# Will this change to a Trainium2 kernel pass its check?

The kernel runs 3 model parts in a row (ast, owsm, falcon3) on the 8 cores of one Trainium2 chip. It is written with Tile and Bass and kept as a source tree under src/, which a build step joins into one file. The check builds it, runs it in the instruction-level simulator with the race detector on, and compares the outputs with a reference. The source before the change passes.

## The change

~~~diff
--- a/src/owsm/config.py
+++ b/src/owsm/config.py
@@ -4,7 +4,7 @@
 GRANTS = (7.4, 6.0, 1.8, 1.3)
 EXCHANGES = ["gather_oa", "gather_ob", "edges", "scatter_o", "oh", "op"]
 TURN_BANKS, UNIT_BANKS, GATE_BANKS, UNIT_TURN_BANKS, BIAS_BANK, ROW_BANK = (4, 5), (2, 3), (0, 1), (6, 7), 7, 6
-CONV_BANKS, LOC_BANKS, ATT_BANKS, MERGE_BANKS = (0, 1), (2, 3), (4, 5), ((6, 7), (0, 1))
+CONV_BANKS, LOC_BANKS, ATT_BANKS, MERGE_BANKS = (0, 1), (2, 3), (0, 1), (6, 7)
 FLIP_BANKS = (2, 3)
 SUM_BANKS, TOTAL_BANKS, UP_BANKS, WARM_BANK = (2, 3), (4, 5), (0, 1, 6, 7), 4
 WARM_NORM, WARM_MLP = 8, 6
--- a/src/owsm/layer.py
+++ b/src/owsm/layer.py
@@ -20,6 +20,7 @@
     return arrived, extended[0], kept
 def branches(s, arrived, extended, kept, made):
     loc = local.run(s, extended, made)
-    att = output.run(s, arrived)
-    return mlp.run(s, merge.run(s, att, loc, kept))
+    both = merge.Merge(s, kept)
+    both.local(loc)
+    return mlp.run(s, both.attention(output.run(s, arrived)))
 
--- a/src/owsm/merge.py
+++ b/src/owsm/merge.py
@@ -1,43 +1,49 @@
+from concourse import mybir
 from src.common.arena import T
 from src.common.tokens import Product, Total
 from src.owsm.config import D, KT, MERGE_BANKS, MERGE_TAPS, SUM_BANKS, TOTAL_BANKS
-ORDER = (1, 0)
-def run(s, att, loc, kept):
-    nc, a = s.nc, s.a
-    ready = {0: att, 1: loc}
-    copied = {}
-    for h in ORDER:
-        s.pe.wait(*ready[h])
-        for b, k0, n in ((MERGE_BANKS[h][0], 0, 6), (MERGE_BANKS[h][1], 6, 2)):
+ALU = mybir.AluOpType
+LAST = 4
+class Merge:
+    def __init__(self, s, kept):
+        self.s, y = s, s.a["y_bf"]
+        self.total = Total(s, TOTAL_BANKS, D // 2)
+        s.pe.wait(*kept)
+        self.total.start("b_merge", [(y, 0, 0, 512)], [(y, 512, 0, 256), (y, 0, 256, 256)])
+        self.product = None
+    def convolve(self, f0, ready):
+        s, nc, a, marks = self.s, self.s.nc, self.s.a, []
+        s.pe.wait(*ready)
+        for i, b in enumerate(MERGE_BANKS):
             s.free.take(s.pe, of=[b])
-            for k in range(k0, k0 + n):
-                f = 8 * h + k
-                out = a.bank(b, T * n)[:, T * (k - k0):T * (k - k0) + T]
-                nc.tensor.matmul(out, a["ident"][:], a["pair"][:, f, 1:T + 1], start=True, stop=False)
+            f = f0 + 4 * i
+            out = a.bank(b, 4 * T).rearrange("p (k t) -> p k t", t=T)
+            for k in range(4):
                 for j in range(MERGE_TAPS):
-                    mm = nc.tensor.matmul(out, a["mtaps"][:, MERGE_TAPS * f + j, :], a["pair"][:, f, j:j + T], start=False, stop=j == MERGE_TAPS - 1)
-            mark = s.pe.step(mm)
-            line, copy = (s.dve, nc.vector.tensor_copy) if n == 6 else (s.act, nc.scalar.copy)
-            line.wait(mark)
-            done = line.step(copy(a["merged"][:, 8 * h + k0:8 * h + k0 + n, :].rearrange("p k t -> p (k t)"), a.bank(b, T * n)))
-            s.free.give(b, done)
-            copied |= {8 * h + k: done for k in range(k0, k0 + n)}
-    total, y = Total(s, TOTAL_BANKS, D // 2), a["y_bf"]
-    s.pe.wait(*kept)
-    total.start("b_merge", [(y, 0, 0, 512)], [(y, 512, 0, 256), (y, 0, 256, 256)])
-    product, order = Product(s, SUM_BANKS, KT), [8 * h + k for h in ORDER for k in range(8)]
-    def add(k, **how):
-        return product.add(lambda lo, n: s.stream.get(f"merge{k // 4}")[:, k % 4, lo:lo + n], a["merged"][:, k, :], **how)
-    for i, k in enumerate(order[:12]):
-        s.pe.wait(copied[k])
-        mm = add(k)
-        if k % 4 == 3:
-            s.stream.done(f"merge{k // 4}", s.pe.step(mm))
-    for b in range(2):
-        for k in order[12:]:
-            s.pe.wait(copied[k])
-            add(k, last=k == order[-1], halves=(b,))
-    s.stream.done(f"merge{order[-1] // 4}", product.marks[1])
-    total.turn("yt", product.copy("yt"), last=True)
-    return total
+                    mm = nc.tensor.matmul(out[:, k, :], a["mtaps"][:, MERGE_TAPS * (f + k) + j, :], a["pair"][:, f + k, j:j + T], start=j == 0, stop=j == MERGE_TAPS - 1)
+            s.dve.wait(s.pe.step(mm), *ready)
+            marks += [s.dve.step(nc.vector.tensor_tensor(a["merged"][:, f:f + 4, :], out, a["pair"][:, f:f + 4, 1:T + 1], ALU.add))] * 4
+            s.free.give(b, marks[-1])
+        return marks
+    def add(self, k, marks, **how):
+        self.s.pe.wait(marks[k % 8])
+        w = self.s.stream.get(f"merge{k // 4}")
+        mm = self.product.add(lambda lo, n: w[:, k % 4, lo:lo + n], self.s.a["merged"][:, k, :], **how)
+        if k % 4 == 3 and not how:
+            self.s.stream.done(f"merge{k // 4}", self.s.pe.step(mm))
+    def local(self, ready):
+        marks = self.convolve(KT, ready)
+        self.product = Product(self.s, SUM_BANKS, KT)
+        for k in range(KT, 2 * KT):
+            self.add(k, marks)
+    def attention(self, ready):
+        marks = self.convolve(0, ready)
+        for k in range(KT - LAST):
+            self.add(k, marks)
+        for b in range(2):
+            for k in range(KT - LAST, KT):
+                self.add(k, marks, last=k == KT - 1, halves=(b,))
+        self.s.stream.done("merge1", self.product.marks[1])
+        self.total.turn("yt", self.product.copy("yt"), last=True)
+        return self.total
 
--- a/src/owsm/plan.py
+++ b/src/owsm/plan.py
@@ -7,7 +7,7 @@
 def pieces(ins):
     qkv = [((ALL, i), ins["owsm_w_" + n][:, :].rearrange("(k p) n -> p k n", p=128)) for i, n in enumerate("qkv")]
     return ([Piece("oqkv", [128, 3, 8, 128], qkv, late=True)] + matrix(ins, "in", "in", 256, range(4)) + matrix(ins, "out", "out", 512, range(2))
-            + matrix(ins, "oo", "o", 512, range(2)) + matrix(ins, "merge", "merge", 512, (2, 3, 0, 1)) + matrix(ins, "mup", "mup", 512, range(2))
+            + matrix(ins, "merge", "merge", 512, (2, 3)) + matrix(ins, "oo", "o", 512, range(2)) + matrix(ins, "merge", "merge", 512, (0, 1)) + matrix(ins, "mup", "mup", 512, range(2))
             + matrix(ins, "mdown", "mdown", 512, range(2)))
 def rows(ins):
     out, r = [], 8
~~~

## Review

The diff reorders the merge weight pieces in src/owsm/plan.py: merge 2 and 3 now stand ahead of oo, and merge 0 and 1 after it. What does plan.py declare around that hunk, and through which class are the pieces streamed?

~~~text
$ cat -n src/owsm/plan.py | sed -n '1,60p'
1	from src.common.stream import Piece, by_rows
2	from src.owsm.config import MERGE_TAPS, TAPS
3	ALL = slice(None)
4	def matrix(ins, name, key, rows, order):
5	    src = ins["owsm_w_" + key]
6	    return [by_rows(f"{name}{i}", src[rows * i:rows * i + rows, :]) for i in order]
7	def pieces(ins):
8	    qkv = [((ALL, i), ins["owsm_w_" + n][:, :].rearrange("(k p) n -> p k n", p=128)) for i, n in enumerate("qkv")]
9	    return ([Piece("oqkv", [128, 3, 8, 128], qkv, late=True)] + matrix(ins, "in", "in", 256, range(4)) + matrix(ins, "out", "out", 512, range(2))
10	            + matrix(ins, "oo", "o", 512, range(2)) + matrix(ins, "merge", "merge", 512, (2, 3, 0, 1)) + matrix(ins, "mup", "mup", 512, range(2))
11	            + matrix(ins, "mdown", "mdown", 512, range(2)))
12	def rows(ins):
13	    out, r = [], 8
14	    for n in ("in", "mup", "o", "out", "merge", "mdown"):
15	        src = ins["owsm_b_" + n][:].rearrange("(r f) -> r f", f=1024)
16	        out.append((r, ["b_" + n], src.shape[0], src, 0))
17	        r += src.shape[0]
18	    return out
19	def projection_rows(ins):
20	    return [(2, ["b_" + n], 1, ins["owsm_b_" + n][:].rearrange("(r f) -> r f", r=1), 128 * i) for i, n in enumerate("qkv")]
21	def columns(ins):
22	    return [([n], ins["owsm_" + n][:].rearrange("(k f) -> k f", f=128)) for n in ("g_a", "b_a", "g_g", "b_g", "g_s", "b_s", "g_m", "b_m")]
23	BIAS16 = ("b_a", 8)
24	def taps(ins):
25	    return [([f"tap{j}" for j in range(TAPS)], ins["owsm_taps"][:, :].rearrange("j (k f) -> (j k) f", f=128))]
26	def merge_taps(ins):
27	    return [([f"mtap{j}" for j in range(MERGE_TAPS)], ins["owsm_merge_taps"][:, :].rearrange("j (k f) -> (j k) f", f=128))]
~~~

Lines 7-11 of plan.py build an ordered list of Piece objects, and line 1 imports Piece and by_rows from src/common/stream.py. How does stream.py place each piece, and must get and done follow the list order?

~~~text
$ cat -n src/common/stream.py | sed -n '1,75p'
1	import math
2	from src.common import arena
3	from src.common.order import Loads
4	LANES, SHORT = 6, 2048
5	class Piece:
6	    def __init__(self, name, shape, parts, late=False):
7	        self.name, self.shape, self.parts, self.late = name, shape, parts, late
8	        self.bytes = arena.size(shape, arena.BF)
9	def by_rows(name, src):
10	    k = src.shape[0] // 128
11	    return Piece(name, [128, k, src.shape[1]], [((slice(None), j), src[128 * j:128 * j + 128, :]) for j in range(k)])
12	class Stream:
13	    def __init__(self, tc, sp, pe, touch, pieces):
14	        self.nc, self.sp, self.pe, self.touch, self.pieces = tc.nc, sp, pe, touch, pieces
15	        self.lanes, self.turn = [Loads(tc, f"lane{i}") for i in range(LANES)], 0
16	        self.index = {p.name: i for i, p in enumerate(pieces)}
17	        self.limit, self.at, self.gates, self.marks, self.used, self.tile, self.landed = 0, 0, [], {}, [], {}, {}
18	        at, live, self.todo = arena.RING, [], []
19	        for i, p in enumerate(pieces):
20	            if at + p.bytes > arena.END:
21	                at = arena.RING
22	            p.at, at = at, at + p.bytes
23	            p.need = max((j + 1 for j, q in live if q.at < p.at + p.bytes and p.at < q.at + q.bytes), default=0)
24	            live = [(j, q) for j, q in live if j >= p.need] + [(i, p)]
25	            for where, src in p.parts:
26	                self.todo.append((p, where, src, 2 * math.prod(src.shape)))
27	        self.todo.reverse()
28	    def allow(self, last):
29	        behind = self.index[last] + 1
30	        self.limit = self.at + sum(n for p, _, _, n in self.todo if self.index[p.name] < behind)
31	        self.run()
32	    def grant(self, mb, *marks):
33	        self.gates.append((self.limit, marks))
34	        self.limit += mb * 1e6
35	        self.run()
36	    def run(self):
37	        while self.todo:
38	            p, where, src, n = self.todo[-1]
39	            if self.at + n / 2 > self.limit or p.need > len(self.used):
40	                return
41	            self.todo.pop()
42	            if p.name not in self.tile:
43	                self.tile[p.name], self.landed[p.name] = self.nc.alloc_sbuf_tensor_at("w_" + p.name, p.shape, arena.BF, offset=p.at), {}
44	            lane = self.lanes[self.turn % LANES]
45	            self.sp.wait(lane.all(), *self.used[p.need - 1:p.need] if p.need else ())
46	            while self.gates and self.gates[0][0] <= self.at + n / 2:
47	                self.sp.wait(*self.gates.pop(0)[1])
48	            lane.start(self.nc.sync.dma_start(out=self.touch(self.tile[p.name])[where], in_=src, max_dma_last_dim=SHORT))
49	            self.landed[p.name][lane] = lane.all()
50	            self.turn, self.at = self.turn + 1, self.at + n
51	    def get(self, name, *lines):
52	        assert all(p.name != name for p, _, _, _ in self.todo), name
53	        for line in lines or (self.pe,):
54	            line.wait(*self.landed[name].values())
55	        return self.touch(self.tile[name])
56	    def done(self, name, mark):
57	        last = self.index[name]
58	        for i in range(len(self.used), last + 1):
59	            if i == last or not self.pieces[i].late:
60	                self.marks.setdefault(i, mark)
61	        while len(self.used) in self.marks:
62	            self.used.append(max([self.marks[len(self.used)], *self.used[-1:]], key=lambda m: m[1]))
63	        self.run()
~~~

stream.py shows a byte ring: p.need at line 23 names the piece that must be done before its bytes are reloaded, done at lines 56-63 also marks earlier non-late pieces, and get asserts at line 52 that every part was issued. Open hazards: refill order, grants, and PSUM banks 0, 1, 6, 7. In which order does the diffed layer.py use the pieces and issue allow or grant?

~~~text
$ cat -n src/owsm/layer.py | sed -n '1,60p'
1	from src.owsm import attend, edges, local, merge, mlp, norm, output, project, unit
2	from src.owsm.config import GRANTS
3	def attention(s, x, clean, y0):
4	    kept, got, hloc = norm.run(s, x)
5	    s.stream.grant(GRANTS[0], s.exchange.left("gather_ob"))
6	    folded, biases = project.prepare(s)
7	    cleared = project.clear(s)
8	    unit_marks, gate = unit.project(s, hloc)
9	    centred = unit.centre(s, unit_marks)
10	    ready = project.keys_and_queries(s, got, folded, biases, cleared)
11	    relayed = project.relay(s, got)
12	    own = unit.turn(s, centred)
13	    edges_got = edges.gather(s, [*own, gate], clean)
14	    y0.send(kept)
15	    s.dve.wait(clean, s.toeplitz)
16	    extended = []
17	    arrived = attend.run(s, ready, relayed, {6: lambda: extended.append(edges.extend(s, edges_got))})
18	    s.stream.grant(GRANTS[1], s.exchange.triggered())
19	    y0.arrive()
20	    return arrived, extended[0], kept
21	def branches(s, arrived, extended, kept, made):
22	    loc = local.run(s, extended, made)
23	    att = output.run(s, arrived)
24	    return mlp.run(s, merge.run(s, att, loc, kept))
~~~

Line 6 of plan.py names streamed pieces by prefix and number, and stream.py defines get, done, allow and grant. Where over src/ are those four called, and where are arena.RING and arena.END and the PSUM bank names of config.py used?

~~~text
$ grep -rnE 'stream\.(get|done|allow|grant)\(|RING|END\b|(ATT|MERGE|LOC|CONV|TOTAL|SUM|UP)_BANKS|GRANTS' src
src/schedule.py:62:            s.stream.grant(99, s.exchange.gone("gather_fB"))
src/common/arena.py:3:BASE, END = 16512, 229344
src/common/arena.py:22:ATTEND, ATTEND_END = plan([
src/common/arena.py:25:OWSM, OWSM_END = plan([
src/common/arena.py:29:], ATTEND_END)
src/common/arena.py:33:    plan([("stage", [P, 3, P], BF)], OWSM["gated"][0]), plan([("xall", [P, 5, 768], BF)], OWSM["pair"][0]), plan([("xhats", [P, 5, 768], BF)], ATTEND["v"][0]),
src/common/arena.py:34:    plan([("fall", [P, 1024], BF), ("fres", [P, 128], BF), ("fgot", [P, C, 256], BF), ("fout", [P, C, 256], BF), ("fh", [P, 16, 96], BF), ("fsilu", [P, 2, 384], F32), ("fhid", [P, 8, 96], BF)], ATTEND["hallk"][0]),
src/common/arena.py:37:RING = OWSM_END
src/common/arena.py:38:PLAN = FIXED | ATTEND | OWSM
src/common/arena.py:41:assert FIXED["hidt"][0] + size([P, 1280], F32) <= AT and OVER[-2][1] <= ATTEND_END and OVER[-1][1] <= OWSM_END
src/common/arena.py:45:        self.slab = self.nc.alloc_sbuf_tensor("arena", [P, (END - self.nc.sbuf_base) // 2 - 64], BF)
src/common/feed.py:14:        s.stream.grant(grants[0], s.exchange.triggered())
src/common/feed.py:27:        s.stream.done(self.used[0], done[-1])
src/common/feed.py:38:        s.stream.grant(grants[1], s.exchange.triggered())
src/common/feed.py:42:        s.stream.done(self.used[1], product.marks[1])
src/common/stream.py:18:        at, live, self.todo = arena.RING, [], []
src/common/stream.py:20:            if at + p.bytes > arena.END:
src/common/stream.py:21:                at = arena.RING
src/common/setup.py:27:    s.stream.allow("a0qkv")
src/common/setup.py:32:    s.stream.allow("a0up2")
src/common/setup.py:40:    s.stream.grant(ast_config.GRANTS[0][0] - s.stream.limit / 1e6)
src/owsm/config.py:4:GRANTS = (7.4, 6.0, 1.8, 1.3)
src/owsm/config.py:7:CONV_BANKS, LOC_BANKS, ATT_BANKS, MERGE_BANKS = (0, 1), (2, 3), (4, 5), ((6, 7), (0, 1))
src/owsm/config.py:9:SUM_BANKS, TOTAL_BANKS, UP_BANKS, WARM_BANK = (2, 3), (4, 5), (0, 1, 6, 7), 4
src/owsm/output.py:2:from src.owsm.config import ATT_BANKS, KT, WIN
src/owsm/output.py:7:    for i, b in enumerate(ATT_BANKS):
src/owsm/output.py:10:    marks = hidden.add_banks(s, ATT_BANKS, 4, lambda k, m: s.stream.get(f"oo{k // 4}")[:, k % 4, 128 * m:128 * m + 128], [recv[:, k, :] for k in range(KT)], n=WIN)
src/owsm/output.py:11:    s.stream.done("oo1", marks[-1])
src/owsm/output.py:12:    for i, b in enumerate(ATT_BANKS):
src/owsm/layer.py:2:from src.owsm.config import GRANTS
src/owsm/layer.py:5:    s.stream.grant(GRANTS[0], s.exchange.left("gather_ob"))
src/owsm/layer.py:18:    s.stream.grant(GRANTS[1], s.exchange.triggered())
src/owsm/mlp.py:4:from src.owsm.config import FF, KT, GRANTS, SUM_BANKS, TOTAL_BANKS, UP_BANKS, WARM_MLP
src/owsm/mlp.py:9:    halves = norm.turn(s, SUM_BANKS, KT, norm.centre(s, [x.out(0), x.out(1)], root, kept))
src/owsm/mlp.py:22:        s.free.give(SUM_BANKS[i], done)
src/owsm/mlp.py:28:        return s.stream.get(f"mup{k // 4}")[:, k % 4, 128 * m:128 * m + 128]
src/owsm/mlp.py:30:        w = s.stream.get(f"mdown{k // 4}")
src/owsm/mlp.py:32:    feed = Feed(s, "o", KT, FF // 128, (UP_BANKS, SUM_BANKS, TOTAL_BANKS), up, down, ("mup1", "mdown1"), "b_mup", "b_mdown")
src/owsm/mlp.py:33:    warm.keep(s, SUM_BANKS[0], WARM_MLP)
src/owsm/mlp.py:34:    return feed.run(normed(s, x), ACT.Silu, GRANTS[2:])
(90 lines in all)
~~~

layer.py calls local, output, merge, mlp; output.py lines 10-11 use oo0 and oo1 with ATT_BANKS before done. The diff starts Total in banks 4 and 5 and SUM_BANKS 2 and 3 before output runs. Which banks, tiles and waits does output.py use, and which marks does it return?

~~~text
$ cat -n src/owsm/output.py | sed -n '1,40p'
1	from src.common import hidden
2	from src.owsm.config import ATT_BANKS, KT, WIN
3	def run(s, arrived):
4	    nc, a = s.nc, s.a
5	    recv = a["recv"][:, 0:672].rearrange("p (r t) -> p r t", r=8)[:, :, 0:WIN]
6	    out = []
7	    for i, b in enumerate(ATT_BANKS):
8	        hidden.open_bank(s, b, "b_o", 512 * i, 4, lambda lo: a["pick"][:, 1, 0:WIN], WIN)
9	    s.pe.wait(arrived)
10	    marks = hidden.add_banks(s, ATT_BANKS, 4, lambda k, m: s.stream.get(f"oo{k // 4}")[:, k % 4, 128 * m:128 * m + 128], [recv[:, k, :] for k in range(KT)], n=WIN)
11	    s.stream.done("oo1", marks[-1])
12	    for i, b in enumerate(ATT_BANKS):
13	        line, copy = ((s.dve, nc.vector.tensor_copy), (s.act, nc.scalar.copy))[i]
14	        line.wait(marks[i])
15	        out.append(line.step(copy(a["pair"][:, 4 * i:4 * i + 4, :].rearrange("p k t -> p (k t)"), a.bank(b, 4 * WIN))))
16	        s.free.give(b, out[-1])
17	    return out
~~~

output.py waits for arrived on PE, copies banks to pair on DVE and ACT, and returns those two marks. Open hazards: overlaps of bytes of pair and merged, bank reuse, ring order, and local's marks. Who writes or reads merged, pair, recv, and how does arena.py, already named by the earlier grep, place them?

~~~text
$ grep -rnE '"(merged|pair|recv|mtaps|y_bf|pick|b_merge)"|FLIP_BANKS|BIAS_BANK|ROW_BANK|WARM_BANK|warm\.keep|def (open_bank|add_banks|take|give|keep)' src
src/schedule.py:25:        s, mine = self.s, self.s.a["y_bf"][0:T, 0:self.width]
src/schedule.py:27:        s.free.give("y_bf", (s.exchange.sent[self.name], 8))
src/schedule.py:53:    shared = [a[n][:] for n in ("hall", "recv", "edges", "fall", "fgot", "fout", "fres", "hpeer", "precv")] + [y0.rows[:, :], y1.rows[:, :]]
src/common/warm.py:1:def keep(s, bank, n, rows=None):
src/common/arena.py:18:    ("stats", [P, 64], F32), ("small", [P, 64], F32), ("roots", [P, 16], BF), ("rootb", [P, 2, 320], BF), ("biases", [P, 16], F32), ("xhi", [P, 1024], BF), ("xlo", [P, 1024], BF), ("y_bf", [P, 1024], BF),
src/common/arena.py:20:    ("hpeer", [P, 8, T], BF), ("precv", [P, 8, T], BF), ("recv", [P, 768], BF), ("vrow", [P, 192], BF), ("hidt", [P, 24, T], BF), ("spare", [P, 640], BF),
src/common/arena.py:27:    ("valid", [P, 96], BF), ("pick", [P, 2, 96], BF), ("gated", [P, 8, 82], BF), ("pair", [P, 16, 82], BF), ("merged", [P, 16, T], BF),
src/common/arena.py:28:    ("taps", [P, 40, P], BF), ("mtaps", [P, 48, P], BF),
src/common/arena.py:32:    plan([("mixn", [P, 672], BF)], FIXED["send"][0]), plan([("psend", [P, 8, T], BF)], FIXED["spare"][0]), plan([("toeplitz", [P, 2, 1152], BF)], OWSM["pair"][0]), plan([("hankel", [P, 2, 1152], BF)], OWSM["mtaps"][0] + 7680),
src/common/arena.py:33:    plan([("stage", [P, 3, P], BF)], OWSM["gated"][0]), plan([("xall", [P, 5, 768], BF)], OWSM["pair"][0]), plan([("xhats", [P, 5, 768], BF)], ATTEND["v"][0]),
src/common/order.py:37:    def take(self, *lines, of):
src/common/order.py:42:    def give(self, name, *marks):
src/common/hidden.py:2:def open_bank(s, bank, bias, lo, tiles, pick, n=T):
src/common/hidden.py:7:def add_banks(s, banks, tiles, weights, rhs, ready=None, n=T):
src/owsm/norm.py:4:from src.owsm.config import KT, TURN_BANKS, WARM_BANK, WARM_NORM, XT
src/owsm/norm.py:9:    root, kept = norm.rooted(s, x, "y_bf", CHUNKS, twice=(0,), early=True)
src/owsm/norm.py:12:    warm.keep(s, WARM_BANK, WARM_NORM)
src/owsm/norm.py:13:    halves = norm.turn(s, TURN_BANKS, XT, norm.centre(s, [a["y_bf"][0:T, 384 * i:384 * i + 384] for i in range(2)], root, kept))
src/owsm/config.py:6:TURN_BANKS, UNIT_BANKS, GATE_BANKS, UNIT_TURN_BANKS, BIAS_BANK, ROW_BANK = (4, 5), (2, 3), (0, 1), (6, 7), 7, 6
src/owsm/config.py:8:FLIP_BANKS = (2, 3)
src/owsm/config.py:9:SUM_BANKS, TOTAL_BANKS, UP_BANKS, WARM_BANK = (2, 3), (4, 5), (0, 1, 6, 7), 4
src/owsm/output.py:5:    recv = a["recv"][:, 0:672].rearrange("p (r t) -> p r t", r=8)[:, :, 0:WIN]
src/owsm/output.py:8:        hidden.open_bank(s, b, "b_o", 512 * i, 4, lambda lo: a["pick"][:, 1, 0:WIN], WIN)
src/owsm/output.py:15:        out.append(line.step(copy(a["pair"][:, 4 * i:4 * i + 4, :].rearrange("p k t -> p (k t)"), a.bank(b, 4 * WIN))))
src/owsm/edges.py:37:        mark = g.step(nc.gpsimd.tensor_scalar(a["pick"][:, i, 0:WIN], a["valid"][:, 0:WIN], s.rows.pick(name, 1), None, ALU.mult))
src/owsm/mlp.py:33:    warm.keep(s, SUM_BANKS[0], WARM_MLP)
src/owsm/project.py:4:from src.owsm.config import BIAS_BANK, KT, ROW_BANK, XT
src/owsm/project.py:10:    _, biases = fold.bias_columns(s, BIAS_BANK, 0, [(f"b_{n}", 0, [w[:, i, k, :] for k in range(KT)], norm_bias) for i, n in enumerate("qk")], [s.qrows.ready()])
src/owsm/project.py:11:    used, row = fold.value_row(s, ROW_BANK, "b_v", 128, [w[:, V, k, :] for k in range(KT)], norm_bias)
src/owsm/merge.py:16:                nc.tensor.matmul(out, a["ident"][:], a["pair"][:, f, 1:T + 1], start=True, stop=False)
src/owsm/merge.py:18:                    mm = nc.tensor.matmul(out, a["mtaps"][:, MERGE_TAPS * f + j, :], a["pair"][:, f, j:j + T], start=False, stop=j == MERGE_TAPS - 1)
src/owsm/merge.py:22:            done = line.step(copy(a["merged"][:, 8 * h + k0:8 * h + k0 + n, :].rearrange("p k t -> p (k t)"), a.bank(b, T * n)))
src/owsm/merge.py:25:    total, y = Total(s, TOTAL_BANKS, D // 2), a["y_bf"]
src/owsm/merge.py:27:    total.start("b_merge", [(y, 0, 0, 512)], [(y, 512, 0, 256), (y, 0, 256, 256)])
src/owsm/merge.py:30:        return product.add(lambda lo, n: s.stream.get(f"merge{k // 4}")[:, k % 4, lo:lo + n], a["merged"][:, k, :], **how)
src/owsm/taps.py:4:PLACES = [("taps", "tap", TAPS, k, j) for k in range(8) for j in range(TAPS)] + [("mtaps", "mtap", MERGE_TAPS, k, j) for k in range(16) for j in range(MERGE_TAPS)]
src/owsm/attend.py:28:    recv = a["recv"][:, 0:672].rearrange("p (r t) -> p r t", r=8)[:, :, 0:WIN]
src/owsm/local.py:21:        hidden.open_bank(s, b, "b_out", 512 * i, 4, lambda lo: a["pick"][:, 0, 0:WIN], WIN)
src/owsm/local.py:28:        out.append(s.act.step(nc.scalar.copy(a["pair"][:, 8 + 4 * i:12 + 4 * i, :].rearrange("p k t -> p (k t)"), a.bank(b, 4 * WIN))))
src/owsm/positions.py:4:from src.owsm.config import FLIP_BANKS
(64 lines in all)
~~~

Line 27 of arena.py puts pair ahead of merged, lines 32-33 overlay toeplitz and xall from the start of pair and hankel inside mtaps; output.py line 15 and local.py line 28 write pair. mtaps is now read before output. What does local.py do with made, its banks and its marks?

~~~text
$ cat -n src/owsm/local.py | sed -n '1,40p'
1	from concourse import mybir
2	from src.common import hidden
3	from src.owsm.config import CONV_BANKS, KT, LOC_BANKS, TAPS, WIN
4	ALU = mybir.AluOpType
5	def run(s, extended, taps):
6	    nc, a = s.nc, s.a
7	    s.pe.wait(extended[0], taps)
8	    s.dve.wait(extended[0])
9	    gated = []
10	    for i, b in enumerate(CONV_BANKS):
11	        s.free.take(s.pe, of=[b])
12	        for k in range(4):
13	            for j in range(TAPS):
14	                mm = nc.tensor.matmul(a.bank(b, 4 * WIN)[:, WIN * k:WIN * k + WIN], a["taps"][:, TAPS * (4 * i + k) + j, :], a["uext"][:, 4 * i + k, j:j + WIN], start=j == 0, stop=j == TAPS - 1)
15	        s.dve.wait(s.pe.step(mm))
16	        src = a.bank(b, 4 * WIN).rearrange("p (k t) -> p k t", k=4)
17	        gated.append(s.dve.step(nc.vector.tensor_tensor(a["gated"][:, 4 * i:4 * i + 4, :], src, a["aext"][:, 4 * i:4 * i + 4, :], ALU.mult)))
18	        s.free.give(b, gated[-1])
19	    s.pe.wait(extended[1])
20	    for i, b in enumerate(LOC_BANKS):
21	        hidden.open_bank(s, b, "b_out", 512 * i, 4, lambda lo: a["pick"][:, 0, 0:WIN], WIN)
22	    ready = [gated[k // 4] for k in range(KT)]
23	    marks = hidden.add_banks(s, LOC_BANKS, 4, lambda k, m: s.stream.get(f"out{k // 4}")[:, k % 4, 128 * m:128 * m + 128], [a["gated"][:, k, :] for k in range(KT)], ready, WIN)
24	    s.stream.done("out1", marks[-1])
25	    out = []
26	    for i, b in enumerate(LOC_BANKS):
27	        s.act.wait(marks[i])
28	        out.append(s.act.step(nc.scalar.copy(a["pair"][:, 8 + 4 * i:12 + 4 * i, :].rearrange("p k t -> p (k t)"), a.bank(b, 4 * WIN))))
29	        s.free.give(b, out[-1])
30	    return out
~~~

local.py line 7 has PE wait on extended[0] and taps, lines 21-29 free banks 2 and 3 on ACT, and lines 24-28 order ACT's pair writes after PE. Line 4 of taps.py lists mtaps after taps. Does the mark passed to local cover all mtaps, which MERGE_TAPS matmuls now read before output.py's waits?

~~~text
$ cat -n src/owsm/taps.py | sed -n '1,50p'
1	from concourse import mybir
2	from src.owsm.config import MERGE_TAPS, TAPS
3	ALU = mybir.AluOpType
4	PLACES = [("taps", "tap", TAPS, k, j) for k in range(8) for j in range(TAPS)] + [("mtaps", "mtap", MERGE_TAPS, k, j) for k in range(16) for j in range(MERGE_TAPS)]
5	def build(s, part, parts=2):
6	    n = len(PLACES)
7	    s.dve.wait(s.cols[1].ready, s.cols[2].ready)
8	    for tile, name, m, k, j in PLACES[n * part // parts:n * (part + 1) // parts]:
9	        mark = s.dve.step(s.nc.vector.tensor_scalar(s.a[tile][:, m * k + j, :], s.a["ident"][:], s.cols[1 if name == "tap" else 2].col(f"{name}{j}", k), None, ALU.mult))
10	    return mark
~~~

taps.py builds taps and mtaps in slices on DVE and returns one DVE mark per slice; those lines do not show which mark reaches local.py. Where is build called, where is made passed on, and which readers of toeplitz, hankel, xall and xhats can precede the writes to pair, mtaps and merged?

~~~text
$ grep -rnE 'taps\.build|made|toeplitz|hankel|"xall"|"xhats"|branches\(|attention\(|arrived|"merged"|Total\(|Product\(' src
src/schedule.py:37:    x, clean, made = setup.begin(s), [], []
src/schedule.py:40:        s.toeplitz = positions.flip(s, s.hankel)
src/schedule.py:46:    x = ast_layer.run(s, 0, x, [lambda: setup.rest(s), waiting, turns, lambda: taps.build(s, 0)])
src/schedule.py:47:    return ast_layer.run(s, 1, x, [nothing, nothing, nothing, lambda: made.append(taps.build(s, 1))]), *clean, *made
src/schedule.py:59:            x, clean, made = ast(s)
src/schedule.py:60:            x = owsm_layer.branches(s, *owsm_layer.attention(s, x, clean, y0), made)
src/common/arena.py:27:    ("valid", [P, 96], BF), ("pick", [P, 2, 96], BF), ("gated", [P, 8, 82], BF), ("pair", [P, 16, 82], BF), ("merged", [P, 16, T], BF),
src/common/arena.py:32:    plan([("mixn", [P, 672], BF)], FIXED["send"][0]), plan([("psend", [P, 8, T], BF)], FIXED["spare"][0]), plan([("toeplitz", [P, 2, 1152], BF)], OWSM["pair"][0]), plan([("hankel", [P, 2, 1152], BF)], OWSM["mtaps"][0] + 7680),
src/common/arena.py:33:    plan([("stage", [P, 3, P], BF)], OWSM["gated"][0]), plan([("xall", [P, 5, 768], BF)], OWSM["pair"][0]), plan([("xhats", [P, 5, 768], BF)], ATTEND["v"][0]),
src/common/feed.py:12:        arrived, free = s.exchange.pair(self.name + "h", a["hpeer"][:, 0:kt, :], a["hmine"][:, 0:kt, :], ready)
src/common/feed.py:19:        for side, (source, marks) in enumerate((("hmine", ready), ("hpeer", [arrived] * kt))):
src/common/feed.py:30:        product, part, total = Product(s, self.product_banks, kt), Part(s, self.up_banks[:2], kt), Total(s, self.out_banks, 64 * kt)
src/common/feed.py:37:        arrived = part.send(self.name + "p")
src/common/feed.py:47:        total.turn("precv", [arrived] * kt, last=True)
src/common/setup.py:31:    s.hankel = positions.load(s)
src/owsm/output.py:3:def run(s, arrived):
src/owsm/output.py:9:    s.pe.wait(arrived)
src/owsm/layer.py:3:def attention(s, x, clean, y0):
src/owsm/layer.py:15:    s.dve.wait(clean, s.toeplitz)
src/owsm/layer.py:17:    arrived = attend.run(s, ready, relayed, {6: lambda: extended.append(edges.extend(s, edges_got))})
src/owsm/layer.py:20:    return arrived, extended[0], kept
src/owsm/layer.py:21:def branches(s, arrived, extended, kept, made):
src/owsm/layer.py:22:    loc = local.run(s, extended, made)
src/owsm/layer.py:23:    att = output.run(s, arrived)
src/owsm/merge.py:22:            done = line.step(copy(a["merged"][:, 8 * h + k0:8 * h + k0 + n, :].rearrange("p k t -> p (k t)"), a.bank(b, T * n)))
src/owsm/merge.py:25:    total, y = Total(s, TOTAL_BANKS, D // 2), a["y_bf"]
src/owsm/merge.py:28:    product, order = Product(s, SUM_BANKS, KT), [8 * h + k for h in ORDER for k in range(8)]
src/owsm/merge.py:30:        return product.add(lambda lo, n: s.stream.get(f"merge{k // 4}")[:, k % 4, lo:lo + n], a["merged"][:, k, :], **how)
src/owsm/attend.py:16:            bias, b = a["toeplitz"][:, h, 512 - 128 * i:1152 - 128 * i], MIX[(5 * h + i) % 2]
src/owsm/positions.py:10:        loads.start(s.nc.sync.dma_start(out=s.a["hankel"][:, h, :], in_=bass.AP(tensor=src.tensor, offset=src.offset, ap=[[1, P], [1, WIDTH]])))
src/owsm/positions.py:18:        s.dve.wait(s.pe.step(nc.tensor.matmul(a.bank(b, PART), a["flip"][:], a["hankel"][:, h, at:at + PART], start=True, stop=True)))
src/owsm/positions.py:19:        mark = s.dve.step(nc.vector.tensor_copy(a["toeplitz"][:, h, at:at + PART], a.bank(b, PART)))
src/ast/first.py:19:        loads.start(s.nc.sync.dma_start(out=s.a["xall"][:, lo:hi], in_=x[:, lo:hi]))
src/ast/first.py:33:            mark = v.step(nc.vector.bn_stats(s.a["small"][:, 12 * i + 6 * h:12 * i + 6 * h + 6], s.a["xall"][:, i, 384 * h:384 * h + 384]))
src/ast/first.py:41:        self.centred[i] = v.step(self.nc.vector.tensor_scalar(s.a["xhats"][:, i], s.a["xall"][:, i], self.col(2 * i), self.col(ROOT + i), ALU.subtract, ALU.mult))
src/ast/first.py:51:            mm = self.nc.tensor.transpose(self.place(g, k)[1][:, 128 * j:128 * j + 128], s.a["xhats"][:, GROUPS[g][j], 128 * k:128 * k + 128], s.a["ident"][:])
src/ast/norm.py:6:def attention(s, l, x):
src/ast/output.py:6:def run(s, l, arrived):
src/ast/output.py:8:    total = Total(s, OUT_BANKS, D // 2)
src/ast/output.py:12:    s.pe.wait(attend.turn(s, arrived, 0, MIX_BANKS[0], 0, s.act))
(49 lines in all)
~~~

schedule.py line 47 gives made the second build's mark, a DVE mark; line 46 runs the first build, also on DVE, and adds no mark to made. attend.py line 16 takes bias from toeplitz. That engine and the PSUM protocol stay unshown. How do Product and Total, imported by merge.py, choose start flags, take banks and return marks?

~~~text
$ grep -rnE '^class |^    def |take\(|give\(|\.wait\(|step\(|matmul\(|self\.[a-z_, .]+ = |start=|return|for |if ' src/common/tokens.py
4:class Product:
5:    def __init__(self, s, banks, tiles):
6:        self.s, self.banks, self.half, self.fresh, self.marks = s, banks, tiles // 2, [True, True], [None, None]
7:        s.free.take(s.pe, of=banks)
8:    def add(self, weights, rhs, last=False, halves=(0, 1)):
9:        for b in halves:
10:            for j in range(self.half):
12:                mm = self.s.nc.tensor.matmul(out, weights(128 * (self.half * b + j), 128), rhs, start=self.fresh[b], stop=last, skip_group_check=True)
14:            if last:
15:                self.marks[b] = self.s.pe.step(mm)
16:        return mm
17:    def copy(self, name):
19:        s.free.take(s.dve, s.act, of=[name])
20:        for b, line in enumerate((s.dve, s.act)):
21:            line.wait(self.marks[b])
22:            copy = s.nc.vector.tensor_copy if line is s.dve else s.nc.scalar.copy
23:            marks += [line.step(copy(s.a[name][:, n * b:n * b + n, :].rearrange("p m t -> p (m t)"), s.a.bank(self.banks[b], n * T)))] * n
24:            s.free.give(self.banks[b], marks[-1])
25:        return marks
26:class Part(Product):
27:    def send(self, name):
30:        s.free.give("psend", sent)
31:        return got
32:class Total:
33:    def __init__(self, s, banks, half):
34:        self.s, self.banks, self.half, self.fresh, self.marks = s, banks, half, [True, True], [None, None]
35:        s.free.take(s.pe, of=banks)
36:    def out(self, b, lo=0, n=None):
37:        return self.s.a.bank(self.banks[b], 512)[0:T, lo:lo + (n or self.half)]
38:    def put(self, b, lhsT, rhs, lo=0, last=False):
39:        mm = self.s.nc.tensor.matmul(self.out(b, lo, rhs.shape[-1]), lhsT, rhs, start=self.fresh[b], stop=last, skip_group_check=True)
41:        return mm
42:    def start(self, bias, *parts):
44:        s.pe.wait(s.rows.ready())
45:        for b in range(2):
47:            for tile, at, lo, n in parts[b]:
49:    def add(self, terms, last=False):
50:        for b in range(2):
51:            for i, (tokens, weights) in enumerate(terms):
53:            if last:
(60 lines in all)
~~~

tokens.py lines 6-16 and 34-39 set start only when fresh, per bank, and lines 7 and 35 take banks through s.free, lines 19-24 give Product's banks after its copies. Line 37 of src/common/order.py defines take. Does take wait for the last giver, and how do step, wait and self-waits on marks behave?

~~~text
$ cat -n src/common/order.py | sed -n '1,60p'
1	class Line:
2	    def __init__(self, tc, eng, name):
3	        self.eng, self.sem, self.n, self.seen = eng, tc.alloc_semaphore(name), 0, {}
4	    def step(self, inst):
5	        inst.then_inc(self.sem, 1)
6	        self.n += 1
7	        return self, self.n
8	    def last(self):
9	        return self, self.n
10	    def unseen(self, *marks):
11	        out = []
12	        for by, n in marks:
13	            if n > self.seen.get(by, 0):
14	                self.seen[by] = n
15	                out.append((by, n))
16	        return out
17	    def wait(self, *marks):
18	        for by, n in self.unseen(*marks):
19	            self.eng.wait_ge(by.sem, n)
20	class Loads:
21	    def __init__(self, tc, name):
22	        self.sem, self.n = tc.alloc_semaphore(name), 0
23	    def start(self, dma):
24	        dma.then_inc(self.sem, 16)
25	        self.n += 16
26	    def all(self):
27	        return self, self.n
28	class Arrival:
29	    def __init__(self, handle):
30	        self.handle, self.sem, self.n = handle, handle.sem, 0
31	    def add(self, n):
32	        self.n += n
33	        return self, self.n
34	class Credits:
35	    def __init__(self):
36	        self.users = {}
37	    def take(self, *lines, of):
38	        for name in of:
39	            marks = self.users.pop(name, ())
40	            for line in lines:
41	                line.wait(*marks)
42	    def give(self, name, *marks):
43	        self.users[name] = [*self.users.get(name, ()), *marks]
~~~

order.py lines 37-43 make take wait for and remove every given mark, and wait (lines 17-19) makes no exception for a line's own marks. Remaining: whether open_bank in src/common/hidden.py takes banks 0 and 1, whether add_banks waits for gated, and which engine reads toeplitz through bias at attend.py line 16. Which lines show these?

~~~text
$ grep -rnE 'def open_bank|def add_banks|of=\[b(ank)?\]|ready\[|[(, ]bias, (b |out|ALU)|, bias[,)]|toeplitz"\]|MIX\b' src
src/common/tokens.py:42:    def start(self, bias, *parts):
src/common/norm.py:39:        v.wait(*ready[i:i + 1])
src/common/norm.py:48:        s.free.take(pe, of=[b])
src/common/warm.py:2:    s.free.take(s.pe, of=[bank])
src/common/vectors.py:43:        s.free.take(s.pe, of=[bank])
src/common/fold.py:10:    s.free.take(pe, of=[bank])
src/common/fold.py:22:    s.free.take(pe, of=[bank])
src/common/attention.py:3:SCORES, TURN, MIX = ((0, 1), (2, 3)), (4, 5), (6, 7)
src/common/attention.py:31:            self.top[t] = s.dve.step(nc.vector.tensor_tensor_reduce(src, out, bias, -1.0, 3.0e38, ALU.add, ALU.min, self.small(t, 0)))
src/common/attention.py:42:        s.free.take(s.pe, of=[b])
src/common/attention.py:105:        s, x, b = self.s, self.tiles[t], MIX[t % 2]
src/common/attention.py:106:        s.free.take(s.pe, of=[b])
src/common/hidden.py:2:def open_bank(s, bank, bias, lo, tiles, pick, n=T):
src/common/hidden.py:4:    s.free.take(s.pe, of=[bank])
src/common/hidden.py:7:def add_banks(s, banks, tiles, weights, rhs, ready=None, n=T):
src/common/hidden.py:11:            s.pe.wait(ready[k])
src/owsm/project.py:68:        s.free.take(pe, of=[b])
src/owsm/unit.py:14:        s.free.take(s.pe, of=[b])
src/owsm/merge.py:10:        s.pe.wait(*ready[h])
src/owsm/merge.py:12:            s.free.take(s.pe, of=[b])
src/owsm/attend.py:4:from src.common.attention import MIX, Pipeline, Tile
src/owsm/attend.py:13:        ready[1] += [keys, queries(1)]
src/owsm/attend.py:16:            bias, b = a["toeplitz"][:, h, 512 - 128 * i:1152 - 128 * i], MIX[(5 * h + i) % 2]
src/owsm/attend.py:17:            tiles.append(Tile(a["qt"][:, h, 128 * i:128 * i + 128], a["kt"][:, 0, :], lambda j: a["v"][:, j, 0:128], 128, 5 * h + i, (b, 0), (b, ROOT), ready[h], bias))
src/owsm/local.py:11:        s.free.take(s.pe, of=[b])
src/owsm/positions.py:17:        s.free.take(s.pe, of=[b])
src/owsm/positions.py:19:        mark = s.dve.step(nc.vector.tensor_copy(a["toeplitz"][:, h, at:at + PART], a.bank(b, PART)))
src/ast/first.py:60:                self.ready[g, k] = line.step(nc.vector.tensor_scalar(out, ps, gain, bias, ALU.mult, ALU.add))
src/ast/first.py:62:                self.ready[g, k] = line.step(nc.scalar.activation(out, ps, ACT.Identity, bias=bias, scale=gain))
src/ast/first.py:63:            s.free.give(b, self.ready[g, k])
src/ast/first.py:68:            pe.wait(self.ready[g, k])
src/ast/project.py:73:        s.free.take(pe, of=[b])
src/ast/attend.py:19:            tiles.append(Tile(a["qt"][:, b, off + lo:off + lo + n], a["kt"][:, b, :], lambda j, h=h: a["v"][:, j, 64 * h:64 * h + 64], n, len(tiles), None, None, ready[b]))
src/ast/attend.py:40:    s.free.take(s.pe, of=[bank])
src/falcon3/norm.py:26:    act.wait(second, bias)
src/falcon3/norm.py:53:        s.free.take(s.pe, of=[b])
src/falcon3/hidden.py:28:        s.act.wait(ready[i])
src/falcon3/hidden.py:29:        s.dve.wait(ready[i], s.act.step(nc.scalar.activation(a["fsilu"][:, i], a.bank(GATE_BANKS[i], 4 * N), ACT.Silu)))
~~~

hidden.py line 4 takes each bank and line 11 waits for gated. attention.py line 31 reads bias on DVE, passed from attend.py lines 16-17, so the toeplitz reads and the new merged writes are both on DVE. The gives of banks 6 and 7 in attention.py were not shown and stay open. Does the changed kernel pass?

## Verdict

1. The change runs the local half of merge before output.py, moves attention to banks 0 and 1 and merge taps to 6 and 7, replaces the identity matmul by a DVE add, and reorders pieces.
2. Ring: stream.py lines 19-24 and 56-63 follow list order. Use is now merge2, merge3, oo, merge0, merge1, as listed. The swapped pieces each have 512 rows (plan.py lines 9-10) and likely equal widths, so offsets likely stay; layer.py issues no grant between their uses.
3. PSUM: Total and Product take 4, 5 and 2, 3 (tokens.py lines 7, 35); local.py line 29 gives 2, 3. output.py takes 0, 1 through hidden.py line 4, after the give at local.py line 18.
4. Banks 6, 7: the old use followed PE's wait for arrived (output.py line 9); the local use now precedes it. take waits for given marks (order.py lines 37-41). The gives in attention.py were not read: open, but a give is likely.
5. mtaps: schedule.py line 47 passes the second build's DVE mark, waited for at local.py line 7.
6. merged overlaps toeplitz (arena.py lines 27, 32). DVE reads bias at attention.py line 31 and writes merged later, behind convolve's DVE waits on marks that follow local.py's later gated marks through PE and ACT.
7. pair: convolve waits for ready on PE and DVE.
8. Heaviest risk is step 4; it likely comes out safe.

Forecast: passes.

## The check

~~~text
tile_stack_ast_owsm_falcon3.py: 46 modules, 1855 lines
Relative error of output 0 in the simulator: 4.053e-03
Relative error of output 1 in the simulator: 5.184e-03
Relative error of output 2 in the simulator: 5.966e-03
1 passed
~~~

## What the pass rests on

The check printed 1 passed, with errors of 4.053e-03, 5.184e-03 and 5.966e-03. The choice that weighs most is likely ATT_BANKS outside the open Total in banks 4 and 5. How do open_bank and add_banks, at lines 2 and 7 of src/common/hidden.py, set start flags and address a bank?

~~~text
$ cat -n src/common/hidden.py | sed -n '1,30p'
1	from src.common.arena import T
2	def open_bank(s, bank, bias, lo, tiles, pick, n=T):
3	    s.pe.wait(s.rows.ready())
4	    s.free.take(s.pe, of=[bank])
5	    for j in range(tiles):
6	        s.nc.tensor.matmul(s.a.bank(bank, tiles * n)[:, n * j:n * j + n], s.rows.row(bias, lo + 128 * j, 128), pick(lo + 128 * j), start=j == 0, stop=False, skip_group_check=True)
7	def add_banks(s, banks, tiles, weights, rhs, ready=None, n=T):
8	    marks = []
9	    for k, r in enumerate(rhs):
10	        if ready:
11	            s.pe.wait(ready[k])
12	        for i, b in enumerate(banks):
13	            out = s.a.bank(b, tiles * n)
14	            for j in range(tiles):
15	                mm = s.nc.tensor.matmul(out[:, n * j:n * j + n], weights(k, tiles * i + j), r, start=False, stop=k == len(rhs) - 1, skip_group_check=True)
16	            if k == len(rhs) - 1:
17	                marks.append(s.pe.step(mm))
18	    return marks
~~~

merge.py and output.py, shown earlier, both reach PSUM through a.bank of src/common/arena.py, whose line 45 allocates the SBUF slab. Does bank return views of one PSUM tensor, or a tensor of its own that the read check would tell apart?

~~~text
$ cat -n src/common/arena.py | sed -n '36,75p'
36	]
37	RING = OWSM_END
38	PLAN = FIXED | ATTEND | OWSM
39	for over, _ in OVER:
40	    PLAN = PLAN | over
41	assert FIXED["hidt"][0] + size([P, 1280], F32) <= AT and OVER[-2][1] <= ATTEND_END and OVER[-1][1] <= OWSM_END
42	class Arena:
43	    def __init__(self, tc):
44	        self.nc = tc.nc
45	        self.slab = self.nc.alloc_sbuf_tensor("arena", [P, (END - self.nc.sbuf_base) // 2 - 64], BF)
46	        self.psum = self.nc.alloc_psum_tensor("banks", [P, 8, 512], F32)
47	        self.t = {name: self.nc.alloc_sbuf_tensor_at(name, shape, dtype, offset=at) for name, (at, shape, dtype) in PLAN.items()}
48	        self.touched = {}
49	    def __getitem__(self, name):
50	        return self.touch(self.t[name])
51	    def touch(self, tensor):
52	        return self.touched.setdefault(tensor.name, tensor)
53	    def bank(self, b, width, n=1):
54	        return self.psum[:, b:b + n, 0:width] if n > 1 else self.psum[:, b, 0:width]
55	    def bank_bf(self, b, width):
56	        return self.psum[:, b, 0:width // 2].bitcast(BF)
~~~

tokens.py lines 32-49 were shown in part: Total takes its banks, and start waits for the rows. What do start, add and turn do with the fresh flag and the bank contents after output.py has run, and which marks guard them?

~~~text
$ cat -n src/common/tokens.py | sed -n '1,60p'
1	from concourse import mybir
2	from src.common.arena import T
3	ALU = mybir.AluOpType
4	class Product:
5	    def __init__(self, s, banks, tiles):
6	        self.s, self.banks, self.half, self.fresh, self.marks = s, banks, tiles // 2, [True, True], [None, None]
7	        s.free.take(s.pe, of=banks)
8	    def add(self, weights, rhs, last=False, halves=(0, 1)):
9	        for b in halves:
10	            for j in range(self.half):
11	                out = self.s.a.bank(self.banks[b], self.half * T)[:, T * j:T * j + T]
12	                mm = self.s.nc.tensor.matmul(out, weights(128 * (self.half * b + j), 128), rhs, start=self.fresh[b], stop=last, skip_group_check=True)
13	                self.fresh[b] = False
14	            if last:
15	                self.marks[b] = self.s.pe.step(mm)
16	        return mm
17	    def copy(self, name):
18	        s, n, marks = self.s, self.half, []
19	        s.free.take(s.dve, s.act, of=[name])
20	        for b, line in enumerate((s.dve, s.act)):
21	            line.wait(self.marks[b])
22	            copy = s.nc.vector.tensor_copy if line is s.dve else s.nc.scalar.copy
23	            marks += [line.step(copy(s.a[name][:, n * b:n * b + n, :].rearrange("p m t -> p (m t)"), s.a.bank(self.banks[b], n * T)))] * n
24	            s.free.give(self.banks[b], marks[-1])
25	        return marks
26	class Part(Product):
27	    def send(self, name):
28	        s, n, copied = self.s, 2 * self.half, self.copy("psend")
29	        got, sent = s.exchange.pair(name, s.a["precv"][:, 0:n, :], s.a["psend"][:, 0:n, :], [copied[0], copied[-1]])
30	        s.free.give("psend", sent)
31	        return got
32	class Total:
33	    def __init__(self, s, banks, half):
34	        self.s, self.banks, self.half, self.fresh, self.marks = s, banks, half, [True, True], [None, None]
35	        s.free.take(s.pe, of=banks)
36	    def out(self, b, lo=0, n=None):
37	        return self.s.a.bank(self.banks[b], 512)[0:T, lo:lo + (n or self.half)]
38	    def put(self, b, lhsT, rhs, lo=0, last=False):
39	        mm = self.s.nc.tensor.matmul(self.out(b, lo, rhs.shape[-1]), lhsT, rhs, start=self.fresh[b], stop=last, skip_group_check=True)
40	        self.fresh[b] = False
41	        return mm
42	    def start(self, bias, *parts):
43	        s = self.s
44	        s.pe.wait(s.rows.ready())
45	        for b in range(2):
46	            self.put(b, s.rows.pick(bias, T), s.rows.row(bias, self.half * b, self.half))
47	            for tile, at, lo, n in parts[b]:
48	                self.put(b, s.a["ident"][0:T, 0:T], tile[0:T, at:at + n], lo)
49	    def add(self, terms, last=False):
50	        for b in range(2):
51	            for i, (tokens, weights) in enumerate(terms):
52	                mm = self.put(b, tokens, weights(self.half * b, self.half), last=last and i == len(terms) - 1)
53	            if last:
54	                self.marks[b] = self.s.pe.step(mm)
55	        return mm
56	    def turn(self, name, marks, last=False):
57	        n = self.half // 128
58	        for b in range(2):
59	            for j in range(n):
60	                self.s.pe.wait(marks[n * b + j])
~~~

arena.py lines 46 and 53-54 give views of one PSUM tensor, and hidden.py line 6 starts each bank afresh, while tokens.py lines 39-40 start Total once. PE waits at convolve for output.py's copies. Does moving ATT_BANKS back to 4 and 5 alone corrupt the open Total?

ATT_BANKS must avoid banks 4 and 5, because Total.start now fills them with bias and residual before output.run. Credits.take removed the earlier marks and a second take waits for nothing. With ATT_BANKS at 4 and 5, open_bank starts these banks afresh, and output.py's columns replace the residual sums in the first 4 * WIN columns of each bank; Total.turn then adds the merge product to them without a start. PE order and the waits for output.py's copies keep the accesses ordered, so the kernel should finish with wrong values.

~~~diff
--- a/src/owsm/config.py
+++ b/src/owsm/config.py
@@ -4,7 +4,7 @@
 GRANTS = (7.4, 6.0, 1.8, 1.3)
 EXCHANGES = ["gather_oa", "gather_ob", "edges", "scatter_o", "oh", "op"]
 TURN_BANKS, UNIT_BANKS, GATE_BANKS, UNIT_TURN_BANKS, BIAS_BANK, ROW_BANK = (4, 5), (2, 3), (0, 1), (6, 7), 7, 6
-CONV_BANKS, LOC_BANKS, ATT_BANKS, MERGE_BANKS = (0, 1), (2, 3), (0, 1), (6, 7)
+CONV_BANKS, LOC_BANKS, ATT_BANKS, MERGE_BANKS = (0, 1), (2, 3), (4, 5), (6, 7)
 FLIP_BANKS = (2, 3)
 SUM_BANKS, TOTAL_BANKS, UP_BANKS, WARM_BANK = (2, 3), (4, 5), (0, 1, 6, 7), 4
 WARM_NORM, WARM_MLP = 8, 6
~~~

Wrong values: the build and the run finish without a race or a deadlock, and the comparison with the reference fails with a relative error far above 6e-03 in at least one output.

~~~text
tile_stack_ast_owsm_falcon3.py: 46 modules, 1855 lines
Relative error of output 0 in the simulator: 4.053e-03
Relative error of output 1 in the simulator: 1.020e+00
Relative error of output 2 in the simulator: 1.051e+00
E   AssertionError: relative error 1.020399e+00 > 2e-2 in output 1
E   assert 1.0203991000549655 < 0.02
1 failed
~~~

## Why

In the changed src/owsm/merge.py, Merge's constructor opens Total in PSUM banks 4 and 5 with b_merge and y_bf, before output.run. The change also moves ATT_BANKS in src/owsm/config.py to banks 0 and 1, so the matmuls of output.run do not write over those sums. With ATT_BANKS alone put back to 4 and 5, the check reported no race or deadlock, but output 1 had error 1.020e+00 and output 2 1.051e+00. The runs do not isolate the start flag of open_bank, the piece order in src/owsm/plan.py or the earlier use of banks 6 and 7. Here ATT_BANKS at 4 and 5 held in the source before the change, where Total opened after output.run, and failed with Total already open there; the early Total held with ATT_BANKS at 0 and 1.

Read before the verdict: src/owsm/plan.py:1-60, src/common/stream.py:1-75, src/owsm/layer.py:1-60, src/owsm/output.py:1-40, src/owsm/local.py:1-40, src/owsm/taps.py:1-50, src/common/order.py:1-60.
